# Will this change to a Trainium2 kernel pass its check?

The kernel runs 3 model parts in a row (whispd, granmoe, helium) on the 8 cores of one Trainium2 chip. It is written with Tile and Bass and kept as a source tree under src/, which a build step joins into one file. The check builds it, runs it in the instruction-level simulator with the race detector on, and compares the outputs with a reference. The source before the change passes.

## The change

~~~diff
--- a/src/common/stream.py
+++ b/src/common/stream.py
@@ -1,17 +1,21 @@
-RING = 8
+RING, TRICKLE = 8, 2
 class Load:
-    def __init__(self, name, dst, src, after=()):
-        self.name, self.dst, self.src, self.after = name, dst, src, after
+    def __init__(self, name, dst, src, after=(), trickle=False):
+        self.name, self.dst, self.src, self.after, self.trickle = name, dst, src, after, trickle
 def slot(k, i):
     return k.sem(f"stream.{i % RING}")
-def issue(k, loads, first):
-    for i, load in enumerate(loads, first):
+def complete(k, engine, i):
+    engine.wait_ge(slot(k, i), 16 * (i // RING + 1))
+def issue(k, loads):
+    for i, load in enumerate(loads):
         for name, count in load.after:
             k.sp.wait_ge(k.sem(name), count)
-        if i >= RING:
-            k.sp.wait_ge(slot(k, i), 16 * (i // RING))
+        ahead = i - (TRICKLE if load.trickle else RING)
+        if ahead >= 0:
+            complete(k, k.sp, ahead)
+        if load.trickle and i >= RING:
+            complete(k, k.sp, i - RING)
         k.sp.dma_start(out=load.dst, in_=load.src).then_inc(slot(k, i), 16)
 def need(k, engine, index, name):
-    i = index[name]
-    engine.wait_ge(slot(k, i), 16 * (i // RING + 1))
+    complete(k, engine, index[name])
 
--- a/src/granmoe/experts.py
+++ b/src/granmoe/experts.py
@@ -6,22 +6,24 @@
 from src.common.transpose import turn
 from src.granmoe import tokens
 from src.granmoe.config import EXPERTS
-BLOCK = (0, 0, 2, 2, 2, 2, 6, 6)
+from src.granmoe.loads import TRICKLE
+def block(e, matrix, slot):
+    return slot // 2 * 2 if (e, matrix) in TRICKLE else (0, 0, 2, 2, 2, 2, 6, 6)[slot]
 def products(k, e, slots, index):
     t, ring, order = k.t, e % 2, tokens.ORDER
-    begun = {BLOCK[slot] for slot in order[: order.index(slots[0])]}
+    seen = {(w, block(e, w, slot)) for w in ("wg", "wu") for slot in order[: order.index(slots[0])]}
     for slot in slots:
         if e == 0:
             tokens.ready(k, k.pe, slot)
         for w, bank, done, used in (("wg", 4, "moe.g", "moe.silu"), ("wu", 6, "moe.u", "moe.hid")):
             if slot == order[0] and e >= 2:
                 wait(k, k.pe, (used, e - 1))
-            if BLOCK[slot] not in begun:
-                need(k, k.pe, index, f"{w}{e}.{BLOCK[slot]}")
+            if (w, block(e, w, slot)) not in seen:
+                need(k, k.pe, index, f"{w}{e}.{block(e, w, slot)}")
+                seen.add((w, block(e, w, slot)))
             last = k.pe.matmul(k.ps[bank + ring][:, :], lhsT=t.h_m[:, slot, :], rhs=getattr(t, f"{w}{e}")[:, slot, :], start=slot == order[0], stop=slot == order[-1], skip_group_check=True)
             if slot == order[-1]:
                 last.then_inc(k.sem(done), 1)
-        begun.add(BLOCK[slot])
 def hidden(k, e):
     t, ring = k.t, e % 2
     wait(k, k.act, ("moe.g", e + 1), ("moe.hid", max(e - 1, 0)), ("moe.rs", 2))
--- a/src/granmoe/loads.py
+++ b/src/granmoe/loads.py
@@ -4,18 +4,18 @@
     gain = k.ins["granmoe_g_m"]
     rows = [(k.t.moe_gain_in[:, s : s + n], gain[f : f + 128 * n].rearrange("(p c) -> p c", c=n)) for s, f, n in BLOCKS]
     return rows + [(k.t.gates[:], k.ins["granmoe_gates"][:, :])]
-GATES = {
-    (2, "wu"): [("heads2", 32), ("heads2.left", 32)],
-    (3, "wu"): [("y0", 48)],
-}
+GATES = {(2, "wu"): [("heads2", 32), ("heads2.left", 32)]}
+TRICKLE = ((2, "wg"), (3, "wg"), (3, "wu"))
 def weights(k):
     out = []
     for e in range(EXPERTS):
         for short, name in (("wg", "gate"), ("wu", "up")):
-            src, dst = k.ins["granmoe_w_" + name], getattr(k.t, f"{short}{e}")
+            src, dst, trickle = k.ins["granmoe_w_" + name], getattr(k.t, f"{short}{e}"), (e, short) in TRICKLE
             for s, f, n in BLOCKS:
-                after = GATES.get((e, short), ()) if s == 0 else ()
-                out.append(Load(f"{short}{e}.{s}", dst[:, s : s + n, :], src[e, f : f + 128 * n, :].rearrange("(p c) n -> p c n", c=n), after))
-        out.append(Load(f"wd{e}", getattr(k.t, f"wd{e}")[:], k.ins["granmoe_w_down"][e].rearrange("(p c) n -> p c n", c=4), GATES.get((e, "wd"), ())))
-    return out
+                rows, step = src[e, f : f + 128 * n, :].rearrange("(p c) n -> p c n", c=n), 2 if trickle else n
+                for c in range(0, n, step):
+                    after = GATES.get((e, short), ()) if s + c == 0 else ()
+                    out.append(Load(f"{short}{e}.{s + c}", dst[:, s + c : s + c + step, :], rows[:, c : c + step, :], after, trickle))
+        out.append(Load(f"wd{e}", getattr(k.t, f"wd{e}")[:], k.ins["granmoe_w_down"][e].rearrange("(p c) n -> p c n", c=4)))
+    return out[:-1], out[-1:]
 
--- a/src/main.py
+++ b/src/main.py
@@ -15,11 +15,11 @@
     slab, banks = arena.slab(nc)
     with slab, banks as psum:
         k = Context(tc, ins, psum, shared.PLACES + whispd_plan.PLACES + granmoe_plan.PLACES + helium_plan.PLACES)
-        with tc.tile_critical(name="stack"):
+        with tc.tile_critical(name="stack", no_gpsimd_drain=True):
             schedule.emit(k)
         y0, y1, y2 = outs
-        nc.sync.dma_start(out=y0[0:128, :], in_=k.t.y0[:])
-        nc.sync.dma_start(out=y0[128:192, :], in_=k.t.y0_rest[:])
+        nc.sync.dma_start(out=y2[:, :], in_=k.t.y2[:].rearrange("b r c -> b (r c)"))
+        nc.scalar.dma_start(out=y0[0:128, :], in_=k.t.y0[:])
         nc.sync.dma_start(out=y1[:, :], in_=k.t.y1[:])
-        nc.sync.dma_start(out=y2[:, :], in_=k.t.y2[:].rearrange("b r c -> b (r c)"))
+        nc.scalar.dma_start(out=y0[128:192, :], in_=k.t.y0_rest[:])
 
--- a/src/schedule.py
+++ b/src/schedule.py
@@ -8,8 +8,8 @@
 from src.helium import tokens as helium_tokens
 from src.whispd import biases, cross_attn, cross_kv, cross_q, handover, loads, mlp, norms, out_proj, qkv, self_attn
 def emit(k):
-    experts_weights, (projections, rest) = granmoe_loads.weights(k), helium_loads.weights(k)
-    every = loads.weights(k) + experts_weights[:-1] + projections + experts_weights[-1:] + rest
+    (experts_weights, last_down), (projections, rest) = granmoe_loads.weights(k), helium_loads.weights(k)
+    every = loads.weights(k) + experts_weights + projections + last_down + rest
     index = {load.name: i for i, load in enumerate(every)}
     enter(k, every)
     whispd(k, index)
@@ -18,14 +18,12 @@
     settle(k)
 def enter(k, every):
     vectors.fetch(k, k.sp, "kv", loads.group(k, "kv"))
-    vectors.fetch(k, k.act, "qkv", loads.group(k, "qkv"))
-    vectors.fetch(k, k.act, "gain", loads.group(k, "gain"))
-    stream.issue(k, every, 0)
+    stream.issue(k, every)
     tables.logs(k)
     k.locate()
     consts.emit(k)
     exchange.meet(k)
-    for name in ("cross", "mlp"):
+    for name in ("gain", "qkv", "cross", "mlp"):
         vectors.fetch(k, k.pool, name, loads.group(k, name))
     vectors.fetch(k, k.pool, "granmoe", granmoe_loads.vectors(k))
     vectors.fetch(k, k.pool, "helium", helium_loads.vectors(k))
@@ -33,9 +31,10 @@
     t = k.t
     k.pe.wait_ge(k.sem("consts.pool"), 1)
     warm.spin(k, 40)
-    norms.enter(k, index)
-    biases.emit(k)
-    qkv.seed(k)
+    k.pe.wait_ge(k.sem("vec.kv"), 32)
+    norms.statistics(k, index)
+    biases.emit(k, 0)
+    norms.enter(k)
     cross_kv.turned(k, 0, index)
     cross_kv.lifted(k, 0)
     for i in range(cross_kv.OWN):
@@ -46,6 +45,10 @@
         cross_kv.copies(k, i)
         if i == 0:
             norms.turn_in(k)
+        if i == 2:
+            k.pe.wait_ge(k.sem("vec.qkv"), 48)
+            qkv.seed(k)
+            biases.emit(k, 1)
         if i in (3, 5):
             cross_kv.piece(k, i // 4)
     qkv.emit(k, index)
@@ -62,7 +65,7 @@
     norms.other_gains(k)
     cross_q.seed(k)
     warm.spin(k, 24)
-    out_proj.project(k, "heads", index, "wo", t.mix_all)
+    out_proj.project(k, "heads", index, "wo", 2, t.mix_all)
     norms.before_cross(k, meanwhile=lambda: warm.spin(k, 30))
     cross_q.emit(k, index)
     out_proj.seed_bias(k)
@@ -72,7 +75,7 @@
     mlp.seed(k)
     warm.spin(k, 30, bank=3)
     consts.emit_folds(k)
-    out_proj.project(k, "heads2", index, "wco", t.mix_all2)
+    out_proj.project(k, "heads2", index, "wco", 6, t.mix_all2)
     norms.before_mlp(k, meanwhile=lambda: warm.spin(k, 30, bank=3))
     tables.gelu(k)
     mlp.up(k, index)
--- a/src/whispd/biases.py
+++ b/src/whispd/biases.py
@@ -2,23 +2,17 @@
 from src.common.matmul import row
 from src.common.order import wait
 from src.whispd.config import B_CK, B_CV, B_K, B_V, E
-def emit(k):
-    t, ps, ones = k.t, k.ps, k.t.ones
-    wait(k, k.pe, ("vec.kv", 32), ("vec.qkv", 48), ("consts.dve", 2))
-    for n, first in enumerate((B_CK, B_K)):
-        for h in range(3):
-            at = E if h == 1 else 0
-            last = row(k.pe, ps[6][at : at + E, 3 * n + h : 3 * n + h + 1], t.rows[0:1, first + h * E : first + h * E + E], ones[0:1, 0:1], opens=n == 0 and h < 2)
-    last.then_inc(k.sem("bias.pe"), 1)
-    for n, first in enumerate((B_CV, B_V)):
-        last = row(k.pe, ps[5][:, 192 * n : 192 * n + 192], ones[0:1, 0:128], t.rows[0:1, first : first + 192], opens=n == 0)
-    last.then_inc(k.sem("bias.pe"), 1)
-    wait(k, k.dve, ("bias.pe", 1))
-    by_column = ps[6][:, 0:6].rearrange("p (n h) -> p n h", n=2)
-    k.dve.tensor_copy(out=t.k_bias[0:E, :, 0:3:2], in_=by_column[0:E, :, 0:3:2]).then_inc(k.sem("bias.dve"), 1)
-    k.dve.tensor_copy(out=t.k_bias[E : 2 * E, :, 1], in_=by_column[E : 2 * E, :, 1]).then_inc(k.sem("bias.dve"), 1)
-    wait(k, k.dve, ("bias.pe", 2))
-    k.dve.tensor_copy(out=t.v_bias[:], in_=ps[5][:, 0:384].rearrange("p (n c) -> p n c", n=2)).then_inc(k.sem("bias.dve"), 1)
+def emit(k, n):
+    t, bank, ones = k.t, k.ps[5 + n], k.t.ones
+    first_k, first_v = ((B_CK, B_CV), (B_K, B_V))[n]
+    for h in range(3):
+        at = E if h == 1 else 0
+        row(k.pe, bank[at : at + E, 192 + h : 193 + h], t.rows[0:1, first_k + h * E : first_k + h * E + E], ones[0:1, 0:1], opens=h < 2)
+    row(k.pe, bank[:, 0:192], ones[0:1, 0:128], t.rows[0:1, first_v : first_v + 192], opens=True).then_inc(k.sem("bias.pe"), 1)
+    wait(k, k.dve, ("bias.pe", n + 1))
+    k.dve.tensor_copy(out=t.k_bias[0:E, n, 0:3:2], in_=bank[0:E, 192:195:2]).then_inc(k.sem("bias.dve"), 1)
+    k.dve.tensor_copy(out=t.k_bias[E : 2 * E, n, 1:2], in_=bank[E : 2 * E, 193:194]).then_inc(k.sem("bias.dve"), 1)
+    k.dve.tensor_copy(out=t.v_bias[:, n, :], in_=bank[:, 0:192]).then_inc(k.sem("bias.dve"), 1)
 def keys_out(k, out, bank, n, width, sem):
     t, dve = k.t, k.dve
     both = bank[0:E, 0 : 2 * width].rearrange("e (h r) -> e h r", h=2)
--- a/src/whispd/loads.py
+++ b/src/whispd/loads.py
@@ -17,9 +17,9 @@
 }
 def group(k, name):
     return [vector(k, v) for v in GROUPS[name]]
-def _rows(k, dst, name, pieces=1, after=()):
+def _rows(k, dst, name, pieces=1, after=(), trickle=False):
     w, src, n = getattr(k.t, dst), k.ins["whispd_" + name].rearrange("(p c) n -> p c n", c=6), 6 // pieces
-    return [Load(f"{dst}.{i}", w[:, n * i : n * i + n, :], src[:, n * i : n * i + n, :], after if i == 0 else ()) for i in range(pieces)]
+    return [Load(f"{dst}.{i}", w[:, n * i : n * i + n, :], src[:, n * i : n * i + n, :], after if i == 0 else (), trickle) for i in range(pieces)]
 def weights(k):
     mem = k.ins["whispd_mem"].rearrange("(i p) d -> p i d", p=128)
     down = k.ins["whispd_w_down"].rearrange("(m p) n -> p m n", p=128)
@@ -36,8 +36,8 @@
         *_rows(k, "wv", "w_v"),
         *_rows(k, "wo", "w_o", 2),
         *_rows(k, "wcq", "w_cq"),
-        *_rows(k, "wco", "w_co", 2),
-        *_rows(k, "wup", "w_up", 2),
+        *_rows(k, "wco", "w_co", 6, trickle=True),
+        *_rows(k, "wup", "w_up", 6, trickle=True),
         *[Load(f"wdown.{i}", k.t.wdown[:, 3 * i : 3 * i + 3, :], down[:, 3 * i : 3 * i + 3, :], heads if i == 0 else ()) for i in range(2)],
     ]
 
--- a/src/whispd/mlp.py
+++ b/src/whispd/mlp.py
@@ -16,7 +16,7 @@
     return k.ps[4 + m // 3][:, m % 3 * 96 : m % 3 * 96 + 96]
 def up(k, index):
     t = k.t
-    for i in range(2):
+    for i in (4, 5):
         need(k, k.pe, index, f"wup.{i}")
     for m in range(6):
         for c in ORDER:
--- a/src/whispd/norms.py
+++ b/src/whispd/norms.py
@@ -5,12 +5,14 @@
 from src.whispd.out_proj import residual
 def _of(k, first):
     return k.t.gains[:, first : first + 6]
-def enter(k, index):
+def _tiles(k):
+    return [[(k.t.x[:, i, lo : lo + 384], lo, []) for lo in (0, 384)] for i in range(2)]
+def statistics(k, index):
+    need(k, k.dve, index, "x")
+    prenorm.statistics(k, "ln_a", _tiles(k))
+def enter(k):
     t = k.t
-    need(k, k.dve, index, "x")
-    tiles = [[(t.x[:, i, lo : lo + 384], lo, []) for lo in (0, 384)] for i in range(2)]
-    prenorm.statistics(k, "ln_a", tiles)
-    prenorm.normalize(k, "ln_a", tiles)
+    prenorm.normalize(k, "ln_a", _tiles(k))
     k.dve.wait_ge(k.sem("vec.gain"), 32)
     k.dve.tensor_copy(out=t.gains[:, 0:12], in_=t.gains_in[:, 0:12]).then_inc(k.sem("gains.dve"), 1)
     k.dve.wait_ge(k.sem("gains.dve"), 1)
--- a/src/whispd/out_proj.py
+++ b/src/whispd/out_proj.py
@@ -20,10 +20,10 @@
 def gather(k, name, src, out, after):
     wait(k, k.pool, after)
     exchange.within_half(k, name, lambda g, member: (out[32 * g : 32 * g + 32].rearrange("p j q -> p (j q)"), src[:]))
-def project(k, name, index, weights, mixed):
+def project(k, name, index, weights, pieces, mixed):
     w = getattr(k.t, weights)
-    for i in range(2):
-        need(k, k.pe, index, f"{weights}.{i}")
+    need(k, k.pe, index, f"{weights}.{pieces - 2}")
+    need(k, k.pe, index, f"{weights}.{pieces - 1}")
     exchange.landed(k, k.pe, name, 32)
     for bank, lo, hi in HALVES:
         chain(k.pe, k.ps[bank][0:ROWS, 0 : hi - lo], [(mixed[:, j, :], w[:, j, lo:hi]) for j in range(6)]).then_inc(k.sem(name + ".pe"), 1)
--- a/src/whispd/qkv.py
+++ b/src/whispd/qkv.py
@@ -31,7 +31,7 @@
     both = ps[4][0:E, 0:384].rearrange("e (h q) -> e h q", h=2)
     k.act.copy(out=t.queries[0:E, 0:3:2, :], in_=both[:, :, mine]).then_inc(act, 1)
     k.act.copy(out=t.queries[0:E, 1, :], in_=ps[4][E : 2 * E, mine]).then_inc(act, 1)
-    k.dve.wait_ge(k.sem("qkv.pe"), 2)
+    wait(k, k.dve, ("qkv.pe", 2), ("bias.dve", 6))
     biases.keys_out(k, t.keys[0:E], ps[2], 1, 192, dve)
     k.dve.wait_ge(k.sem("qkv.pe"), 3)
     by_head = lambda ap, j: ap.rearrange("r (j h e) -> r j h e", j=j, h=3)
~~~

## Review

The change touches stream order, expert loads, biases, vector fetches and the final stores. In which order does src/schedule.py emit the work, and what stands before and after the moved bias, norm, gain and qkv fetches?

~~~text
$ cat -n src/schedule.py | sed -n '1,80p'
1	from src.common import consts, exchange, stream, tables, vectors, warm
2	from src.granmoe import combine, experts
3	from src.granmoe import loads as granmoe_loads
4	from src.granmoe import tokens as granmoe_tokens
5	from src.helium import attend, cache, fold, output
6	from src.helium import loads as helium_loads
7	from src.helium import qkv as helium_qkv
8	from src.helium import tokens as helium_tokens
9	from src.whispd import biases, cross_attn, cross_kv, cross_q, handover, loads, mlp, norms, out_proj, qkv, self_attn
10	def emit(k):
11	    experts_weights, (projections, rest) = granmoe_loads.weights(k), helium_loads.weights(k)
12	    every = loads.weights(k) + experts_weights[:-1] + projections + experts_weights[-1:] + rest
13	    index = {load.name: i for i, load in enumerate(every)}
14	    enter(k, every)
15	    whispd(k, index)
16	    granmoe(k, index)
17	    helium(k, index)
18	    settle(k)
19	def enter(k, every):
20	    vectors.fetch(k, k.sp, "kv", loads.group(k, "kv"))
21	    vectors.fetch(k, k.act, "qkv", loads.group(k, "qkv"))
22	    vectors.fetch(k, k.act, "gain", loads.group(k, "gain"))
23	    stream.issue(k, every, 0)
24	    tables.logs(k)
25	    k.locate()
26	    consts.emit(k)
27	    exchange.meet(k)
28	    for name in ("cross", "mlp"):
29	        vectors.fetch(k, k.pool, name, loads.group(k, name))
30	    vectors.fetch(k, k.pool, "granmoe", granmoe_loads.vectors(k))
31	    vectors.fetch(k, k.pool, "helium", helium_loads.vectors(k))
32	def whispd(k, index):
33	    t = k.t
34	    k.pe.wait_ge(k.sem("consts.pool"), 1)
35	    warm.spin(k, 40)
36	    norms.enter(k, index)
37	    biases.emit(k)
38	    qkv.seed(k)
39	    cross_kv.turned(k, 0, index)
40	    cross_kv.lifted(k, 0)
41	    for i in range(cross_kv.OWN):
42	        if i + 1 < cross_kv.OWN:
43	            cross_kv.turned(k, i + 1, index)
44	            cross_kv.lifted(k, i + 1)
45	        cross_kv.products(k, i, index)
46	        cross_kv.copies(k, i)
47	        if i == 0:
48	            norms.turn_in(k)
49	        if i in (3, 5):
50	            cross_kv.piece(k, i // 4)
51	    qkv.emit(k, index)
52	    self_attn.scores(k)
53	    warm.spin(k, 6)
54	    self_attn.maxima(k)
55	    self_attn.shift(k)
56	    warm.spin(k, 8)
57	    self_attn.mix(k)
58	    warm.spin(k, 8)
59	    self_attn.turned(k)
60	    out_proj.gather(k, "heads", t.mix_t, t.mix_all, ("self.dve", 5))
61	    out_proj.seed_x(k, index)
62	    norms.other_gains(k)
63	    cross_q.seed(k)
64	    warm.spin(k, 24)
65	    out_proj.project(k, "heads", index, "wo", t.mix_all)
66	    norms.before_cross(k, meanwhile=lambda: warm.spin(k, 30))
67	    cross_q.emit(k, index)
68	    out_proj.seed_bias(k)
69	    cross_attn.emit(k)
70	    cross_attn.finish(k)
71	    out_proj.gather(k, "heads2", t.mix_t2, t.mix_all2, ("cross.mix_t", 1))
72	    mlp.seed(k)
73	    warm.spin(k, 30, bank=3)
74	    consts.emit_folds(k)
75	    out_proj.project(k, "heads2", index, "wco", t.mix_all2)
76	    norms.before_mlp(k, meanwhile=lambda: warm.spin(k, 30, bank=3))
77	    tables.gelu(k)
78	    mlp.up(k, index)
79	    mlp.quarter(k)
80	    tables.logs(k)
~~~

The change drops the y0 gate of load wu3, so where does src/granmoe/plan.py place the expert weights?

~~~text
$ cat -n src/granmoe/plan.py | sed -n '1,34p'
1	from src.common.arena import lay
2	from src.common.kinds import BF16, F32
3	from src.whispd import plan as before
4	EXPERTS, _ = lay("experts", 0, [(f"{n}{e}", [128, 4, 1024] if n == "wd" else [128, 8, 512], BF16) for e in range(4) for n in ("wg", "wu", "wd")])
5	CONSTS, CONSTS_END = lay("consts", before.CONSTS_END, [
6	    ("moe_gain_in", [128, 8], BF16),
7	    ("moe_gain", [128, 8], F32),
8	    ("gates", [128, 4], BF16),
9	    ("gated", [128, 4], F32),
10	    ("moe_squares", [128, 2], F32),
11	    ("moe_sum", [128, 1], F32),
12	    ("moe_rstd", [128, 1], F32),
13	])
14	LOW, LOW_END = lay("state", 0, [
15	    ("h_m", [128, 8, 128], BF16),
16	    ("eighth", [128, 1024], BF16),
17	    ("silu", [128, 2, 512], F32),
18	    ("hidden", [128, 2, 512], BF16),
19	    ("scratch", [128, 768], BF16),
20	])
21	assert LOW_END <= before.AT["keys_c"]
22	HIGH, HIGH_END = lay("state", before.AT["keys_c"], [
23	    ("hidden_t", [128, 2, 4, 128], BF16),
24	    ("part_m", [128, 1024], BF16),
25	    ("y1_own", [16, 1024], BF16),
26	])
27	assert HIGH_END <= before.AT["keys_c"] + 7680
28	FAR, FAR_END = lay("state", before.AT["values_c"], [
29	    ("y1_in", [128, 1024], BF16),
30	    ("y1", [128, 1024], BF16),
31	    ("x2_own", [3, 1024], BF16),
32	])
33	assert FAR_END <= before.AT["mem_t"] + 1536
34	PLACES = EXPERTS + CONSTS + LOW + HIGH + FAR
~~~

How does src/common/arena.py turn places into bytes, and how many PSUM banks does it hand out?

~~~text
$ cat -n src/common/arena.py | sed -n '1,35p'
1	import math
2	from types import SimpleNamespace
3	from concourse import mybir
4	from src.common.kinds import BF16, F32, width
5	FIRST, END = 16512, 229344
6	REGIONS = {}
7	_at = 0
8	for _name, _size in (("stream", 61440), ("experts", 98304), ("consts", 12800), ("state", 40288)):
9	    REGIONS[_name] = (_at, _size)
10	    _at += _size
11	assert FIRST + _at <= END, FIRST + _at
12	def lay(region, start, rows):
13	    out, at = [], start
14	    for name, shape, dtype in rows:
15	        size = math.prod(shape[1:]) * width(dtype)
16	        out.append((name, shape, dtype, region, at))
17	        at += -(-size // 32) * 32
18	    assert at <= REGIONS[region][1], (region, start, at)
19	    return out, at
20	def place(nc, placings):
21	    t = SimpleNamespace()
22	    for name, shape, dtype, region, at in placings:
23	        tensor = nc.alloc_sbuf_tensor_at(name, list(shape), dtype, offset=FIRST + REGIONS[region][0] + at)
24	        setattr(t, name, tensor)
25	    return t
26	def banks(psum):
27	    wide = psum[:, :].bitcast(BF16)
28	    f32 = [psum[:, 512 * b : 512 * (b + 1)] for b in range(8)]
29	    b16 = [wide[:, 1024 * b : 1024 * (b + 1)] for b in range(8)]
30	    return f32, b16
31	def slab(nc):
32	    return (
33	        nc.sbuf_tensor("slab", [128, END - FIRST], mybir.dt.uint8),
34	        nc.psum_tensor("banks", [128, 8 * 512], F32),
35	    )
~~~

The lines showed experts in their own region of 98304 bytes, so no other tile shares wu3. Which gates do the helium loads carry, now that wu3's y0 wait no longer stands ahead on the queue?

~~~text
$ cat -n src/helium/loads.py | sed -n '1,22p'
1	from src.common.stream import Load
2	READ = (("moe.turned", 2),)
3	def vectors(k):
4	    t = k.t
5	    rows = [(t.hel_gain_in[:].rearrange("p (h c) -> p h c", h=2), k.ins["helium_g_a"].rearrange("(h p c) -> p h c", h=2, c=8))]
6	    for out, name in ((t.cos_in, "cos"), (t.sin_in, "sin")):
7	        src = k.ins["helium_" + name].rearrange("o i -> i o")
8	        rows += [(out[odd:128:2, :], src) for odd in (0, 1)]
9	    return rows
10	def weights(k):
11	    t = k.t
12	    wqkv = t.wqkv[:].rearrange("p (h c) n -> p h c n", h=2)
13	    proj = lambda name: k.ins["helium_w_" + name].rearrange("(h p c) n -> p h c n", h=2, c=8)
14	    cache = lambda name: k.ins[f"helium_{name}_past"].rearrange("b o s e -> s (b o) e")
15	    early, out = [], []
16	    for name, lo, hi in (("q", 0, 256), ("k", 256, 384), ("v", 384, 512)):
17	        for h in range(2):
18	            early.append(Load(f"w{name}_h.{h}", wqkv[:, h, :, lo:hi], proj(name)[:, h], READ))
19	    out.append(Load("k_cache", t.k_cache[:], cache("k"), READ))
20	    out.append(Load("v_cache", t.v_cache[:], cache("v"), READ))
21	    out.append(Load("woh", t.woh[:], k.ins["helium_w_o"].rearrange("(p j) n -> p j n", j=16), READ))
22	    return early, out
~~~

The printed lines settle this much: every helium load carries the moe.turned gate, and experts share no bytes. A hazard that now weighs most: the dropped consts.dve wait before rows read ones. What does src/common/consts.py write, on which engine?

~~~text
$ cat -n src/common/consts.py | sed -n '1,31p'
1	from src.common.kinds import ADD, FREE, GE, NE
2	from src.common.order import wait
3	HIDDEN = -float(2**100)
4	def emit(k):
5	    t, pool, dve = k.t, k.pool, k.dve
6	    p, d = k.sem("consts.pool"), k.sem("consts.dve")
7	    dve.memset(t.ident[:], 0.0)
8	    dve.memset(t.mask[:, 0:192], 0.0)
9	    dve.memset(t.mask[:, 192:288], HIDDEN)
10	    dve.memset(t.mask_t[:, 0:2, :], 0.0)
11	    dve.memset(t.mask_t[:, 2, :], HIDDEN).then_inc(d, 1)
12	    dve.memset(t.ones_col[:], 1.0)
13	    dve.memset(t.quarter[:], 0.25)
14	    dve.memset(t.ones[:], 1.0).then_inc(d, 1)
15	    dve.memset(t.values[:, :, :, 64], 1.0)
16	    dve.memset(t.values_c[:, 0:6, :, 64], 1.0).then_inc(d, 1)
17	    wait(k, pool, ("consts.dve", 1))
18	    for step, (out, op, sign, n) in enumerate(((t.ident[:], NE, 1, 128), (t.mask[:, 96:192], GE, 1, 96), (t.mask_t[:, 1, :], GE, -1, 96))):
19	        wait(k, pool, ("consts.pool", step))
20	        fill = 1.0 if op == NE else HIDDEN
21	        pool.affine_select(out=out, in_=out, compare_op=op, fill=fill, base=0, pattern=[[-sign, n]], channel_multiplier=sign).then_inc(p, 1)
22	    for step, out in enumerate((t.keys[64:65], t.keys_c[64:65]), 3):
23	        wait(k, pool, ("consts.pool", step))
24	        pool.memset(out, 1.0).then_inc(p, 1)
25	def emit_folds(k):
26	    t, dve, d = k.t, k.dve, k.sem("consts.dve")
27	    with k.nc.allow_low_precision(reason="sums of one 1 and zeros"):
28	        for out, rows, n in ((t.fold24, 96, 24), (t.fold16, 128, 16), (t.fold3, 24, 3)):
29	            copies = t.ident[0:rows, 0:rows].rearrange("r (c i) -> r i c", i=n)
30	            dve.tensor_reduce(out=out[:], in_=copies, axis=FREE, op=ADD).then_inc(d, 1)
31	        dve.tensor_tensor(out=t.batch[:], in0=t.ident[0:64, 0:24], in1=t.ident[0:64, 32:56], op=ADD).then_inc(d, 1)
~~~

The lines showed consts.dve reaching 2 after memset of ones, and consts.pool 1 needing consts.dve 1 alone. Does src/common/prenorm.py add any engine wait, on PE in particular, inside statistics?

~~~text
$ cat -n src/common/prenorm.py | sed -n '1,59p'
1	from src.common.kinds import ADD, FN, MUL, SUB
2	from src.common.order import wait
3	from src.common.transpose import turn
4	EPS = 1e-5
5	def statistics(k, name, tiles):
6	    t, d = k.t, k.sem(name + ".dve")
7	    for i, tile in enumerate(tiles):
8	        for j, (src, _, waits) in enumerate(tile):
9	            wait(k, k.dve, *waits)
10	            k.dve.bn_stats(out=t.ln_stats[:, i, j, :], in_=src).then_inc(d, 1)
11	        k.dve.wait_ge(d, 3 * i + 2)
12	        k.dve.bn_aggr(out=t.ln_mean[:, i, :], in_=t.ln_stats[:, i].rearrange("p a b -> p (a b)")).then_inc(d, 1)
13	        rstd(k, name, i)
14	def rstd(k, name, i):
15	    t, a = k.t, k.sem(name + ".act")
16	    wait(k, k.act, (name + ".dve", 3 * i + 3))
17	    k.act.activation(out=t.ln_rstd[:, i : i + 1], in_=t.ln_mean[:, i, 1:2], func=FN.Ln, bias=EPS).then_inc(a, 1)
18	    k.act.wait_ge(a, 2 * i + 1)
19	    k.act.activation(out=t.ln_rstd[:, i : i + 1], in_=t.ln_rstd[:, i : i + 1], func=FN.Exp, scale=-0.5).then_inc(a, 1)
20	def normalize(k, name, tiles):
21	    t, d = k.t, k.sem(name + ".dve")
22	    for i, tile in enumerate(tiles):
23	        k.dve.wait_ge(k.sem(name + ".act"), 2 * i + 2)
24	        for src, first, _ in tile:
25	            xn = t.xn[:, i, first : first + src.shape[-1]]
26	            k.dve.tensor_scalar(out=xn, in0=src, scalar1=t.ln_mean[:, i, 0:1], scalar2=t.ln_rstd[:, i : i + 1], op0=SUB, op1=MUL).then_inc(d, 1)
27	def normalize_banks(k, name, tile):
28	    t, d = k.t, k.sem(name + ".dve")
29	    (one, _, _), (two, first, _) = tile
30	    k.dve.wait_ge(k.sem(name + ".act"), 2)
31	    k.dve.scalar_tensor_tensor(out=t.ln_shift[:], in0=t.ln_mean[:, 0, 0:1], scalar=-1.0, in1=t.ln_rstd[:, 0:1], op0=MUL, op1=MUL).then_inc(d, 1)
32	    k.dve.tensor_scalar(out=t.xn[:, 0, 0:first], in0=one, scalar1=t.ln_mean[:, 0, 0:1], scalar2=t.ln_rstd[:, 0:1], op0=SUB, op1=MUL).then_inc(d, 1)
33	    wait(k, k.act, (name + ".dve", 4))
34	    k.act.activation(out=t.xn[:, 0, first:768], in_=two, func=FN.Identity, scale=t.ln_rstd[:, 0:1], bias=t.ln_shift[:, 0:1]).then_inc(k.sem(name + ".act"), 1)
35	def transposed(k, name, m, gain, bias, bank, out, ready_at):
36	    t, rows = k.t, 96 * m
37	    for i in range(m):
38	        wait(k, k.pe, *ready_at[i])
39	        for part in (0, 1):
40	            dst = k.pb[bank + part]
41	            last = turn(k.pe, [(dst[:, c * rows + i * 96 : c * rows + i * 96 + 96], t.xn[:, i, 3 * part + c : 768 : 6]) for c in range(3)], t.ident)
42	            if i == m - 1:
43	                last.then_inc(k.sem(name + ".pe"), 1)
44	    k.dve.wait_ge(k.sem(name + ".pe"), 1)
45	    for c in range(3):
46	        src = k.pb[bank][:, c * rows : (c + 1) * rows]
47	        k.dve.tensor_scalar(out=out[:, c, :], in0=src, scalar1=gain[:, c : c + 1], scalar2=bias[:, c : c + 1], op0=MUL, op1=ADD).then_inc(k.sem(name + ".lo"), 1)
48	    k.act.wait_ge(k.sem(name + ".pe"), 2)
49	    for c in range(3, 6):
50	        src = k.pb[bank + 1][:, (c - 3) * rows : (c - 2) * rows]
51	        k.act.activation(out=out[:, c, :], in_=src, func=FN.Identity, scale=gain[:, c : c + 1], bias=bias[:, c : c + 1]).then_inc(k.sem(name + ".hi"), 1)
52	def residual(k, name, tile, gain, bias, bank, out, meanwhile):
53	    statistics(k, name, [tile])
54	    normalize_banks(k, name, tile)
55	    meanwhile()
56	    transposed(k, name, 1, gain, bias, bank, out, [[(name + ".dve", 5), (name + ".act", 3)]])
57	ORDER = (0, 3, 1, 4, 2, 5)
58	def ready(k, engine, name, c):
59	    engine.wait_ge(k.sem(name + (".lo" if c < 3 else ".hi")), c % 3 + 1)
~~~

How does opens reach the start flag in src/common/matmul.py, and does row add a wait?

~~~text
$ cat -n src/common/matmul.py | sed -n '1,9p'
1	def chain(pe, out, pairs, opens=False):
2	    last = None
3	    for i, (lhs_t, rhs) in enumerate(pairs):
4	        last = pe.matmul(out, lhsT=lhs_t, rhs=rhs, start=opens and i == 0, stop=i == len(pairs) - 1, skip_group_check=True)
5	    return last
6	def row(pe, out, ones, bias, opens=False):
7	    return chain(pe, out, [(ones, bias)], opens)
8	def split(width, piece=512):
9	    return [(a, min(width, a + piece)) for a in range(0, width, piece)]
~~~

Which banks do turned, lifted and products of src/whispd/cross_kv.py use on PE, and in which order relative to the bias copies?

~~~text
$ cat -n src/whispd/cross_kv.py | sed -n '1,44p'
1	from src.common import exchange
2	from src.common.kinds import ADD
3	from src.common.matmul import chain
4	from src.common.order import wait
5	from src.common.stream import need
6	from src.common.transpose import turn
7	from src.whispd import biases
8	from src.whispd.config import E, HEADS
9	from src.whispd.qkv import pair_and_third
10	OWN = 6
11	PIECES = ((0, 4), (4, 6))
12	def turned(k, i, index):
13	    t = k.t
14	    need(k, k.pe, index, f"mem.{(0, 1, 1, 3, 3, 3)[i]}")
15	    wait(k, k.pe, ("kv.mem_t", i))
16	    turn(k.pe, [(k.pb[7][:, c * 128 : c * 128 + 128], t.mem[:, i, c:768:6]) for c in range(6)], t.ident).then_inc(k.sem("kv.turned"), 1)
17	def lifted(k, i):
18	    t = k.t
19	    wait(k, k.act, ("kv.turned", i + 1), ("kv.pe", max(i - 1, 0)))
20	    k.act.copy(out=t.mem_t[:, i % 2], in_=k.pb[7][:, 0:768].rearrange("p (c r) -> p c r", c=6)).then_inc(k.sem("kv.mem_t"), 1)
21	def products(k, i, index):
22	    t, ps, mem_t = k.t, k.ps[5 + i % 2], k.t.mem_t[:, i % 2]
23	    if i == 0:
24	        need(k, k.pe, index, "wck.0")
25	        need(k, k.pe, index, "wcv.0")
26	        wait(k, k.pe, ("bias.dve", 3))
27	    wait(k, k.pe, ("kv.out", max(3 * i - 3, 0)), ("kv.mem_t", i + 1))
28	    for n, (out, cols) in enumerate(pair_and_third(ps, 128)):
29	        chain(k.pe, out, [(t.wck[:, c, cols], mem_t[:, c, :]) for c in range(6)], opens=n == 0)
30	    chain(k.pe, ps[:, 256:448], [(mem_t[:, c, :], t.wcv[:, c, :]) for c in range(6)]).then_inc(k.sem("kv.pe"), 1)
31	def copies(k, i):
32	    t, ps, out = k.t, k.ps[5 + i % 2], k.sem("kv.out")
33	    wait(k, k.dve, ("kv.pe", i + 1))
34	    biases.keys_out(k, t.keys_c[0:E, i], ps, 0, 128, out)
35	    by_head = lambda ap: ap.rearrange("r (h e) -> r h e", h=HEADS)
36	    k.dve.tensor_tensor(out=t.values_c[:, i, :, 0:E], in0=by_head(ps[:, 256:448]), in1=by_head(t.v_bias[:, 0, :]), op=ADD).then_inc(out, 1)
37	def piece(k, n):
38	    t, (lo, hi) = k.t, PIECES[n]
39	    wait(k, k.pool, ("kv.out", 3 * hi))
40	    flat = lambda ap: ap.rearrange("p i h e -> p (i h e)")
41	    exchange.across_halves(k, f"kv.in{n}", [
42	        (flat(t.keys_c[0:E, OWN + lo : OWN + hi]), flat(t.keys_c[0:E, lo:hi])),
43	        (flat(t.values_c[:, OWN + lo : OWN + hi]), flat(t.values_c[:, lo:hi])),
44	    ])
~~~

The lines showed products for i waiting on kv.out 3*i-3, so products(2) covers only copies(0), whereas the second bias group opens bank 6, which copies(1) reads. Does qkv.seed, placed just before that group, make PE wait for copies(1) or for consts.dve?

~~~text
$ cat -n src/whispd/qkv.py | sed -n '1,39p'
1	from src.common.kinds import ADD, ds
2	from src.common.matmul import chain, row
3	from src.common.order import wait
4	from src.common.stream import need
5	from src.whispd import biases
6	from src.whispd.config import B_Q, E, ROWS
7	def pair_and_third(bank, n):
8	    return ((bank[:, 0:n], slice(0, 2 * E)), (bank[0:E, n : 2 * n], slice(2 * E, 3 * E)))
9	def seed(k):
10	    wait(k, k.pe, ("vec.qkv", 48), ("consts.dve", 2))
11	    for i, (out, cols) in enumerate(pair_and_third(k.ps[4], 192)):
12	        row(k.pe, out, k.t.rows[0:1, B_Q + cols.start : B_Q + cols.stop], k.t.ones[0:1, 0:192], opens=i == 0)
13	def emit(k, index):
14	    t, ps, pe = k.t, k.ps, k.pe
15	    done = k.sem("qkv.pe")
16	    wait(k, pe, ("ln_a.lo", 3), ("ln_a.hi", 3))
17	    for bank, name in ((4, "wq"), (2, "wk")):
18	        need(k, pe, index, name + ".0")
19	        for i, (out, cols) in enumerate(pair_and_third(ps[bank], 192)):
20	            last = chain(pe, out, [(getattr(t, name)[:, c, cols], t.h_t[:, c, :]) for c in range(6)], opens=bank == 2 and i == 0)
21	        last.then_inc(done, 1)
22	    need(k, pe, index, "wv.0")
23	    for j in range(2):
24	        last = chain(pe, ps[3][0:ROWS, j * 192 : j * 192 + 192], [(t.h_t[:, c, j * 96 : j * 96 + 96], t.wv[:, c, :]) for c in range(6)], opens=j == 0)
25	    last.then_inc(done, 1)
26	    copies(k)
27	def copies(k):
28	    t, ps, act, dve = k.t, k.ps, k.sem("qkv.act"), k.sem("qkv.dve")
29	    k.act.wait_ge(k.sem("qkv.pe"), 1)
30	    mine = ds(k.at.act_rows, 96)
31	    both = ps[4][0:E, 0:384].rearrange("e (h q) -> e h q", h=2)
32	    k.act.copy(out=t.queries[0:E, 0:3:2, :], in_=both[:, :, mine]).then_inc(act, 1)
33	    k.act.copy(out=t.queries[0:E, 1, :], in_=ps[4][E : 2 * E, mine]).then_inc(act, 1)
34	    k.dve.wait_ge(k.sem("qkv.pe"), 2)
35	    biases.keys_out(k, t.keys[0:E], ps[2], 1, 192, dve)
36	    k.dve.wait_ge(k.sem("qkv.pe"), 3)
37	    by_head = lambda ap, j: ap.rearrange("r (j h e) -> r j h e", j=j, h=3)
38	    wide = by_head(t.v_bias[0:ROWS, 1, :], 1).broadcast_to([ROWS, 2, 3, E])
39	    k.dve.tensor_tensor(out=t.values[:, :, :, 0:E], in0=by_head(ps[3][0:ROWS, 0:384], 2), in1=wide, op=ADD).then_inc(dve, 1)
~~~

The norm work stands between products(0) and the second bias group. Which PE waits does norms.turn_in in src/whispd/norms.py issue, and on which semaphores and banks?

~~~text
$ cat -n src/whispd/norms.py | sed -n '1,30p'
1	from src.common import prenorm
2	from src.common.order import wait
3	from src.common.stream import need
4	from src.whispd import config as c
5	from src.whispd.out_proj import residual
6	def _of(k, first):
7	    return k.t.gains[:, first : first + 6]
8	def enter(k, index):
9	    t = k.t
10	    need(k, k.dve, index, "x")
11	    tiles = [[(t.x[:, i, lo : lo + 384], lo, []) for lo in (0, 384)] for i in range(2)]
12	    prenorm.statistics(k, "ln_a", tiles)
13	    prenorm.normalize(k, "ln_a", tiles)
14	    k.dve.wait_ge(k.sem("vec.gain"), 32)
15	    k.dve.tensor_copy(out=t.gains[:, 0:12], in_=t.gains_in[:, 0:12]).then_inc(k.sem("gains.dve"), 1)
16	    k.dve.wait_ge(k.sem("gains.dve"), 1)
17	    k.act.wait_ge(k.sem("gains.dve"), 1)
18	def turn_in(k):
19	    t = k.t
20	    ready = [[("ln_a.dve", 8 + 2 * i), ("consts.pool", 1)] for i in range(2)]
21	    prenorm.transposed(k, "ln_a", 2, _of(k, c.GAIN_A), _of(k, c.BIAS_A), 2, t.h_t, ready)
22	def other_gains(k):
23	    wait(k, k.dve, ("vec.cross", 64), ("vec.mlp", 80))
24	    k.dve.tensor_copy(out=k.t.gains[:, 12:36], in_=k.t.gains_in[:, 12:36]).then_inc(k.sem("gains.dve"), 1)
25	    k.dve.wait_ge(k.sem("gains.dve"), 2)
26	    k.act.wait_ge(k.sem("gains.dve"), 2)
27	def before_cross(k, meanwhile):
28	    prenorm.residual(k, "ln_c", residual(k, "heads"), _of(k, c.GAIN_C), _of(k, c.BIAS_C), 2, k.t.h_t[:, :, 0:96], meanwhile)
29	def before_mlp(k, meanwhile):
30	    prenorm.residual(k, "ln_m", residual(k, "heads2"), _of(k, c.GAIN_M), _of(k, c.BIAS_M), 2, k.t.h_t[:, :, 0:96], meanwhile)
~~~

Which engine does keys_out in src/whispd/biases.py use, and on which semaphore does it count, so that three kv.out increments per tile can be placed?

~~~text
$ cat -n src/whispd/biases.py | sed -n '1,27p'
1	from src.common.kinds import ADD
2	from src.common.matmul import row
3	from src.common.order import wait
4	from src.whispd.config import B_CK, B_CV, B_K, B_V, E
5	def emit(k):
6	    t, ps, ones = k.t, k.ps, k.t.ones
7	    wait(k, k.pe, ("vec.kv", 32), ("vec.qkv", 48), ("consts.dve", 2))
8	    for n, first in enumerate((B_CK, B_K)):
9	        for h in range(3):
10	            at = E if h == 1 else 0
11	            last = row(k.pe, ps[6][at : at + E, 3 * n + h : 3 * n + h + 1], t.rows[0:1, first + h * E : first + h * E + E], ones[0:1, 0:1], opens=n == 0 and h < 2)
12	    last.then_inc(k.sem("bias.pe"), 1)
13	    for n, first in enumerate((B_CV, B_V)):
14	        last = row(k.pe, ps[5][:, 192 * n : 192 * n + 192], ones[0:1, 0:128], t.rows[0:1, first : first + 192], opens=n == 0)
15	    last.then_inc(k.sem("bias.pe"), 1)
16	    wait(k, k.dve, ("bias.pe", 1))
17	    by_column = ps[6][:, 0:6].rearrange("p (n h) -> p n h", n=2)
18	    k.dve.tensor_copy(out=t.k_bias[0:E, :, 0:3:2], in_=by_column[0:E, :, 0:3:2]).then_inc(k.sem("bias.dve"), 1)
19	    k.dve.tensor_copy(out=t.k_bias[E : 2 * E, :, 1], in_=by_column[E : 2 * E, :, 1]).then_inc(k.sem("bias.dve"), 1)
20	    wait(k, k.dve, ("bias.pe", 2))
21	    k.dve.tensor_copy(out=t.v_bias[:], in_=ps[5][:, 0:384].rearrange("p (n c) -> p n c", n=2)).then_inc(k.sem("bias.dve"), 1)
22	def keys_out(k, out, bank, n, width, sem):
23	    t, dve = k.t, k.dve
24	    both = bank[0:E, 0 : 2 * width].rearrange("e (h r) -> e h r", h=2)
25	    wide = t.k_bias[0:E, n, 0:3:2].rearrange("e (h o) -> e h o", o=1).broadcast_to([E, 2, width])
26	    dve.tensor_tensor(out=out[:, 0:3:2, :], in0=both, in1=wide, op=ADD).then_inc(sem, 1)
27	    dve.tensor_scalar(out=out[:, 1, :], in0=bank[E : 2 * E, 0:width], scalar1=t.k_bias[E : 2 * E, n, 1:2], scalar2=None, op0=ADD).then_inc(sem, 1)
~~~

The lines showed that neither qkv.seed nor turn_in waits on kv.out, so bank 6 appears unguarded against copies(1). Two waits that could still guard the new accesses are kv.out on PE and consts.dve on PE. Which lines in the whole of src/ wait on or increment kv.out or consts.dve, or name kv.pe, so that no other guard is missed?

~~~text
$ grep -rnE 'kv\.out|consts\.dve|kv\.pe|kv\.mem_t' src
src/common/consts.py:6:    p, d = k.sem("consts.pool"), k.sem("consts.dve")
src/common/consts.py:17:    wait(k, pool, ("consts.dve", 1))
src/common/consts.py:26:    t, dve, d = k.t, k.dve, k.sem("consts.dve")
src/whispd/cross_attn.py:15:        wait(k, k.pe, ("cq.act", 2), ("kv.out", 18))
src/whispd/cross_attn.py:38:    wait(k, k.pe, ("cross.exp", u - 1) if u >= 2 else ("kv.mem_t", 6))
src/whispd/cross_kv.py:15:    wait(k, k.pe, ("kv.mem_t", i))
src/whispd/cross_kv.py:19:    wait(k, k.act, ("kv.turned", i + 1), ("kv.pe", max(i - 1, 0)))
src/whispd/cross_kv.py:20:    k.act.copy(out=t.mem_t[:, i % 2], in_=k.pb[7][:, 0:768].rearrange("p (c r) -> p c r", c=6)).then_inc(k.sem("kv.mem_t"), 1)
src/whispd/cross_kv.py:27:    wait(k, k.pe, ("kv.out", max(3 * i - 3, 0)), ("kv.mem_t", i + 1))
src/whispd/cross_kv.py:30:    chain(k.pe, ps[:, 256:448], [(mem_t[:, c, :], t.wcv[:, c, :]) for c in range(6)]).then_inc(k.sem("kv.pe"), 1)
src/whispd/cross_kv.py:32:    t, ps, out = k.t, k.ps[5 + i % 2], k.sem("kv.out")
src/whispd/cross_kv.py:33:    wait(k, k.dve, ("kv.pe", i + 1))
src/whispd/cross_kv.py:39:    wait(k, k.pool, ("kv.out", 3 * hi))
src/whispd/handover.py:22:    wait(k, k.pe, ("consts.dve", 7))
src/whispd/biases.py:7:    wait(k, k.pe, ("vec.kv", 32), ("vec.qkv", 48), ("consts.dve", 2))
src/whispd/self_attn.py:49:    wait(k, pe, ("consts.dve", 3))
src/whispd/qkv.py:10:    wait(k, k.pe, ("vec.qkv", 48), ("consts.dve", 2))
src/whispd/qkv.py:15:    done = k.sem("qkv.pe")
src/whispd/qkv.py:29:    k.act.wait_ge(k.sem("qkv.pe"), 1)
src/whispd/qkv.py:34:    k.dve.wait_ge(k.sem("qkv.pe"), 2)
src/whispd/qkv.py:36:    k.dve.wait_ge(k.sem("qkv.pe"), 3)
~~~

The list showed no PE wait on kv.out 6 before products(3), and src/whispd/qkv.py line 10 as the earliest PE wait on consts.dve left. Three unordered pairs now point one way. Does the check report a race on bank 6 or on ones?

## Verdict

1. The change halves the bias work: biases.emit(k, 0) uses bank 5, and biases.emit(k, 1) uses bank 6 after cross_kv.copies(2). Before, both groups preceded the cross_kv tiles, and products(0) waited for bias.dve 3 (src/whispd/cross_kv.py line 26).
2. Bank 6 before the new rows: copies(1) reads it on DVE (lines 32 to 36). PE's wait in products(2) is kv.out 3*2-3 = 3, which covers copies(0). qkv.seed waits on vec.qkv and consts.dve; turn_in on ln_a.dve and consts.pool; turned(3) on kv.mem_t 3. None is kv.out 6, so PE's rows and DVE's reads are unordered.
3. Bank 6 after them: products(3) waits for kv.out 3*3-3 = 6, which copies(1) completes. DVE's bias copies stand after copies(2), and no PE wait for bias.dve 6 was added, so products(3) may overwrite bank 6 before they read it.
4. ones: the deleted PE wait for consts.dve 2 ordered the memset of ones. consts.pool 1 demands consts.dve 1 only, and qkv.seed's wait now comes later.
5. Closed: experts have their own region; helium loads keep moe.turned 2; trickle keeps the wait for load i-8, and piece i waits for piece i-2.
6. Open: the undrained pool queue and the last stores. Steps 2 and 3 weigh most.

Forecast: data race.

## The check

~~~text
tile_stack_whispd_granmoe_helium.py: 46 modules, 1501 lines
E   concourse.bass_interp.WorkerRaceCondition: Worker process crashed during simulation: 1 (exit code 1), 2 (exit code 1), 3 (exit code 1), 4 (exit code 1), 5 (exit code 1), 6 (exit code 1), 7 (exit code 1), 8 (exit code 1)
E   Worker 1 raised bass_rust.RaceCondition: Single-core race (core 0)
E   READ(timed_kernel/ones_95) without proper synchronization with prior op WRITE(timed_kernel/ones_95) which is DVE instruction #8, but this READ is only synchronized with DVE instructions through #5.
E   Prior Instruction I-391 : DVE Memset out=[dt.bfloat16@timed_kernel/ones_95_set:[[192, 1], [1, 192]]] mode=Const constant=16256  update:S[consts.dve]++1 layer=timed_kernel
E   Current Instruction I-494 :  PE Matmult wait:S[vec.kv]>=32 out=[dt.float32@banks_set+2752:[[4096, 64], [1, 1]]] in=[dt.bfloat16@timed_kernel/ones_95_set:[[192, 1], [1, 1]], dt.bfloat16@timed_kernel/rows_115_set+768:[[4224, 1], [1, 64]]] start_tensor_calc=True stop_tensor_calc=True tile_size=(32, 64) tile_position=(0, 0)  layer=timed_kernel
E   Prior WRITE AP: PhysicalAccessPattern(ap=[[192, 1], [1, 192]], offset=0, dtype=dt.bfloat16, dynamic_ap_info=None, memref='timed_kernel/ones_95', memsetref='timed_kernel/ones_95_set', shape_register=None, bass_ap=None)
E   Current READ AP: PhysicalAccessPattern(ap=[[192, 1], [1, 1]], offset=0, dtype=dt.bfloat16, dynamic_ap_info=None, memref='timed_kernel/ones_95', memsetref='timed_kernel/ones_95_set', shape_register=None, bass_ap=None)
E   Shadow view of prior WRITE:13
E   Shadow view of current READ:47
E   Prior Instruction Traceback:
E     File "test_sim_stack_whispd_granmoe_helium.py", line 1161, in test_tile_stack_whispd_granmoe_helium
E       _rtest()
E     File "test_sim_stack_whispd_granmoe_helium.py", line 867, in test_tile_stack_whispd_granmoe_helium
E       _ret = tile_stack_whispd_granmoe_helium_kernel(tc, ins, outs)
E     File "src/main.py:19, in tile_stack_whispd_granmoe_helium_kernel
E       schedule__emit(k)
E     File "src/schedule.py:14, in schedule__emit
E       schedule__enter(k, every)
E     File "src/schedule.py:24, in schedule__enter
E       common_consts__emit(k)
E     File "src/common/consts.py:14, in common_consts__emit
E       dve.memset(t.ones[:], 1.0).then_inc(d, 1)
E   Current Instruction Traceback:
E     File "test_sim_stack_whispd_granmoe_helium.py", line 1161, in test_tile_stack_whispd_granmoe_helium
E       _rtest()
E     File "test_sim_stack_whispd_granmoe_helium.py", line 867, in test_tile_stack_whispd_granmoe_helium
E       _ret = tile_stack_whispd_granmoe_helium_kernel(tc, ins, outs)
E     File "src/main.py:19, in tile_stack_whispd_granmoe_helium_kernel
E       schedule__emit(k)
E     File "src/schedule.py:15, in schedule__emit
E       schedule__whispd(k, index)
E     File "src/schedule.py:36, in schedule__whispd
E       whispd_biases__emit(k, 0)
E     File "src/whispd/biases.py:10, in whispd_biases__emit
E       common_matmul__row(k.pe, bank[at : at + whispd_config__E, 192 + h : 193 + h], t.rows[0:1, first_k + h * whispd_config__E : first_k + h * whispd_config__E + whispd_config__E], ones[0:1, 0:1], opens=h < 2)
E     File "src/common/matmul.py:7, in common_matmul__row
E       return common_matmul__chain(pe, out, [(ones, bias)], opens)
E     File "src/common/matmul.py:4, in common_matmul__chain
E       last = pe.matmul(out, lhsT=lhs_t, rhs=rhs, start=opens and i == 0, stop=i == len(pairs) - 1, skip_group_check=True)
E   caused by RuntimeError: in instruction I-494: OpDebugInfo(OpDebugInfoData { op_name: None, tensorizer_id: None, filename: Some("tile_stack_whispd_granmoe_helium.py"), lineno: Some(223), bass_funcname: Some("common_matmul__chain"), kernel_name: Some("test_tile_stack_whispd_granmoe_helium:timed_kernel"), 
E   (The other workers' errors are in this exception's `raised`, and on stderr.)
1 failed
~~~

## Finding the cause

The check named a PE read of ones in biases.emit(k, 0), synchronized with DVE instructions through 5 only, after a memset that is DVE instruction 8. Does the changed src/whispd/biases.py hold the lines to which the missing wait and the bank 6 guard could be added?

~~~text
$ cat -n src/whispd/biases.py | sed -n '1,21p'
1	from src.common.kinds import ADD
2	from src.common.matmul import row
3	from src.common.order import wait
4	from src.whispd.config import B_CK, B_CV, B_K, B_V, E
5	def emit(k, n):
6	    t, bank, ones = k.t, k.ps[5 + n], k.t.ones
7	    first_k, first_v = ((B_CK, B_CV), (B_K, B_V))[n]
8	    for h in range(3):
9	        at = E if h == 1 else 0
10	        row(k.pe, bank[at : at + E, 192 + h : 193 + h], t.rows[0:1, first_k + h * E : first_k + h * E + E], ones[0:1, 0:1], opens=h < 2)
11	    row(k.pe, bank[:, 0:192], ones[0:1, 0:128], t.rows[0:1, first_v : first_v + 192], opens=True).then_inc(k.sem("bias.pe"), 1)
12	    wait(k, k.dve, ("bias.pe", n + 1))
13	    k.dve.tensor_copy(out=t.k_bias[0:E, n, 0:3:2], in_=bank[0:E, 192:195:2]).then_inc(k.sem("bias.dve"), 1)
14	    k.dve.tensor_copy(out=t.k_bias[E : 2 * E, n, 1:2], in_=bank[E : 2 * E, 193:194]).then_inc(k.sem("bias.dve"), 1)
15	    k.dve.tensor_copy(out=t.v_bias[:, n, :], in_=bank[:, 0:192]).then_inc(k.sem("bias.dve"), 1)
16	def keys_out(k, out, bank, n, width, sem):
17	    t, dve = k.t, k.dve
18	    both = bank[0:E, 0 : 2 * width].rearrange("e (h r) -> e h r", h=2)
19	    wide = t.k_bias[0:E, n, 0:3:2].rearrange("e (h o) -> e h o", o=1).broadcast_to([E, 2, width])
20	    dve.tensor_tensor(out=out[:, 0:3:2, :], in0=both, in1=wide, op=ADD).then_inc(sem, 1)
21	    dve.tensor_scalar(out=out[:, 1, :], in0=bank[E : 2 * E, 0:width], scalar1=t.k_bias[E : 2 * E, n, 1:2], scalar2=None, op0=ADD).then_inc(sem, 1)
~~~

The printed message covered one pair of worker 1. Do other workers' messages in check.log name a different pair, such as bank 6, or the same read of ones?

~~~text
$ grep -rnE 'Worker [0-9]+ raised|READ\(|WRITE\(|Conflict|synchronization' check.log
542:E   Worker 1 raised bass_rust.RaceCondition: Single-core race (core 0)
543:E   READ(timed_kernel/ones_95) without proper synchronization with prior op WRITE(timed_kernel/ones_95) which is DVE instruction #8, but this READ is only synchronized with DVE instructions through #5.
~~~

The experts change remains unverified. Does the changed src/granmoe/experts.py wait for each two-row piece before the matmul that reads it?

~~~text
$ cat -n src/granmoe/experts.py | sed -n '1,61p'
1	from src.common import exchange
2	from src.common.kinds import FN, MUL
3	from src.common.matmul import chain
4	from src.common.order import wait
5	from src.common.stream import need
6	from src.common.transpose import turn
7	from src.granmoe import tokens
8	from src.granmoe.config import EXPERTS
9	from src.granmoe.loads import TRICKLE
10	def block(e, matrix, slot):
11	    return slot // 2 * 2 if (e, matrix) in TRICKLE else (0, 0, 2, 2, 2, 2, 6, 6)[slot]
12	def products(k, e, slots, index):
13	    t, ring, order = k.t, e % 2, tokens.ORDER
14	    seen = {(w, block(e, w, slot)) for w in ("wg", "wu") for slot in order[: order.index(slots[0])]}
15	    for slot in slots:
16	        if e == 0:
17	            tokens.ready(k, k.pe, slot)
18	        for w, bank, done, used in (("wg", 4, "moe.g", "moe.silu"), ("wu", 6, "moe.u", "moe.hid")):
19	            if slot == order[0] and e >= 2:
20	                wait(k, k.pe, (used, e - 1))
21	            if (w, block(e, w, slot)) not in seen:
22	                need(k, k.pe, index, f"{w}{e}.{block(e, w, slot)}")
23	                seen.add((w, block(e, w, slot)))
24	            last = k.pe.matmul(k.ps[bank + ring][:, :], lhsT=t.h_m[:, slot, :], rhs=getattr(t, f"{w}{e}")[:, slot, :], start=slot == order[0], stop=slot == order[-1], skip_group_check=True)
25	            if slot == order[-1]:
26	                last.then_inc(k.sem(done), 1)
27	def hidden(k, e):
28	    t, ring = k.t, e % 2
29	    wait(k, k.act, ("moe.g", e + 1), ("moe.hid", max(e - 1, 0)), ("moe.rs", 2))
30	    k.act.activation(out=t.silu[:, ring, :], in_=k.ps[4 + ring][:, :], func=FN.Silu, scale=t.moe_rstd[:, 0:1]).then_inc(k.sem("moe.silu"), 1)
31	    wait(k, k.dve, ("moe.u", e + 1), ("moe.silu", e + 1), ("moe.t", max(e - 1, 0)), ("moe.gated", 1))
32	    k.dve.scalar_tensor_tensor(out=t.hidden[:, ring, :], in0=k.ps[6 + ring][:, :], scalar=t.gated[:, e : e + 1], in1=t.silu[:, ring, :], op0=MUL, op1=MUL).then_inc(k.sem("moe.hid"), 1)
33	def turned(k, e):
34	    t, ring = k.t, e % 2
35	    wait(k, k.pe, ("moe.hid", e + 1), ("moe.hid_t", max(e - 1, 0)))
36	    turn(k.pe, [(k.pb[2 + ring][:, 128 * c : 128 * c + 128], t.hidden[:, ring, c:512:4]) for c in range(4)], t.ident).then_inc(k.sem("moe.t"), 1)
37	    wait(k, k.dve, ("moe.t", e + 1))
38	    if e == 0:
39	        exchange.left(k, k.dve, ("slices", 32), ("heads", 32), ("heads2", 32))
40	    k.dve.tensor_copy(out=t.hidden_t[:, ring], in_=k.pb[2 + ring][:, 0:512].rearrange("f (c t) -> f c t", c=4)).then_inc(k.sem("moe.hid_t"), 1)
41	def down(k, e, index):
42	    t = k.t
43	    need(k, k.pe, index, f"wd{e}")
44	    wait(k, k.pe, ("moe.hid_t", e + 1))
45	    for n in (0, 1):
46	        last = chain(k.pe, k.ps[n][:, :], [(t.hidden_t[:, e % 2, c, :], getattr(t, f"wd{e}")[:, c, 512 * n : 512 * n + 512]) for c in range(4)], opens=e == 0)
47	        if e == EXPERTS - 1:
48	            last.then_inc(k.sem("moe.y"), 1)
49	def emit(k, index, between):
50	    order = tokens.ORDER
51	    products(k, 0, order, index)
52	    hidden(k, 0)
53	    for e in range(1, EXPERTS):
54	        products(k, e, order[:5], index)
55	        turned(k, e - 1)
56	        products(k, e, order[5:], index)
57	        hidden(k, e)
58	        between(e)
59	        down(k, e - 1, index)
60	    turned(k, EXPERTS - 1)
61	    down(k, EXPERTS - 1, index)
~~~

The last stores under no_gpsimd_drain were left open in the verdict. Which lines in docs/ mention a gpsimd drain, or a drain, barrier or exit together with a critical section?

~~~text
$ grep -rnE 'gpsimd.drain|drain.*gpsimd|critical.*(exit|barrier|drain)|(exit|barrier|drain).*critical' docs
(library or docs, not printed)
~~~

The docs hits did not show what the omitted drain leaves unordered; src/granmoe/experts.py does wait for each piece. All printed messages name ones. Do the restored consts.dve wait and the two guards on bank 6, which the same split of biases.emit left unordered, make the check pass?

The message names PE's read of ones in src/whispd/biases.py line 10, from biases.emit(k, 0), against the memset at src/common/consts.py line 14. PE has waited for consts.pool 1, and Pool waits only for consts.dve 1 before it; the memset of ones makes consts.dve 2. The change replaced the line that waited for ("consts.dve", 2) with a bare wait on vec.kv, and qkv.seed's wait comes later. The same split left bank 6 unguarded on both sides: products(2) waits for kv.out 3, so emit(k, 1) may write the bank while copies(1) reads it (kv.out 6), and products(3) waits for kv.out 6 but for no bias.dve 6, so it may overwrite the biases before DVE copies them.

~~~diff
--- a/src/whispd/biases.py
+++ b/src/whispd/biases.py
@@ -5,6 +5,7 @@
 def emit(k, n):
     t, bank, ones = k.t, k.ps[5 + n], k.t.ones
     first_k, first_v = ((B_CK, B_CV), (B_K, B_V))[n]
+    wait(k, k.pe, ("consts.dve", 2), ("kv.out", 6 * n))
     for h in range(3):
         at = E if h == 1 else 0
         row(k.pe, bank[at : at + E, 192 + h : 193 + h], t.rows[0:1, first_k + h * E : first_k + h * E + E], ones[0:1, 0:1], opens=h < 2)
--- a/src/whispd/cross_kv.py
+++ b/src/whispd/cross_kv.py
@@ -24,6 +24,8 @@
         need(k, k.pe, index, "wck.0")
         need(k, k.pe, index, "wcv.0")
         wait(k, k.pe, ("bias.dve", 3))
+    if i == 3:
+        wait(k, k.pe, ("bias.dve", 6))
     wait(k, k.pe, ("kv.out", max(3 * i - 3, 0)), ("kv.mem_t", i + 1))
     for n, (out, cols) in enumerate(pair_and_third(ps, 128)):
         chain(k.pe, out, [(t.wck[:, c, cols], mem_t[:, c, :]) for c in range(6)], opens=n == 0)
~~~

The race on ones should be gone, and bank 6 should raise no conflict, since both sides now have a wait. No cycle should arise, because copies(1) and the bias copies depend on PE work emitted earlier. The check likely passes; the final stores without the Pool drain remain the least certain part.

~~~text
tile_stack_whispd_granmoe_helium.py: 46 modules, 1504 lines
Relative error of output 0 in the simulator: 4.667e-03
Relative error of output 1 in the simulator: 5.049e-03
Relative error of output 2 in the simulator: 6.017e-03
1 passed
~~~

The fix was run again with one part left out at a time (lines of the changed kernel):
- src/whispd/biases.py:8: needed; without it: E   concourse.bass_interp.WorkerRaceCondition: Worker process crashed during simulation: 1 (exit code 1), 2 (exit code 1), 3 (exit code 1), 4 (exit code 1), 5 (exit code 1), 6 (exit code 1), 7 (exit c
- src/whispd/cross_kv.py:27: needed; without it: E   concourse.bass_interp.WorkerRaceCondition: Worker process crashed during simulation: 1 (exit code 1), 2 (exit code 1), 3 (exit code 1), 4 (exit code 1), 5 (exit code 1), 6 (exit code 1), 7 (exit c

## Why

The change deleted PE's wait for consts.dve 2 in src/whispd/biases.py, so biases.emit(k, 0) read ones after waits on consts.pool 1 and vec.kv. Pool waits for consts.dve 1 before it makes consts.pool 1, while the memset of ones makes consts.dve 2; the check reported a RaceCondition on this pair. By the listings, placing the second bias group after copies(2) also left bank 6 unguarded. The passing run added consts.dve 2, kv.out 6 and bias.dve 6. Leaving out bias.dve 6, or line 8 with the other two, brought back a WorkerRaceCondition whose pair is not printed, so kv.out 6 is not isolated. To carry away: PE's read of ones failed behind consts.pool 1, and held behind PE's own wait for consts.dve 2, the count its memset makes.

Read before the verdict: src/schedule.py:1-80, src/granmoe/plan.py:1-34, src/common/arena.py:1-35, src/helium/loads.py:1-22, src/common/consts.py:1-31, src/common/prenorm.py:1-59, src/common/matmul.py:1-9, src/whispd/cross_kv.py:1-44, src/whispd/qkv.py:1-39, src/whispd/norms.py:1-30, src/whispd/biases.py:1-27.
